# Will this change to a Trainium2 kernel pass its check?

The kernel runs 3 model parts in a row (eva02, sana, gemma270) on the 8 cores of one Trainium2 chip. It is written with Tile and Bass and kept as a source tree under src/, which a build step joins into one file. The check builds it, runs it in the instruction-level simulator with the race detector on, and compares the outputs with a reference. The source before the change passes.

## The change

~~~diff
--- a/src/eva02/attention.py
+++ b/src/eva02/attention.py
@@ -46,17 +46,17 @@
     s.pe.wait(*pr.read["val", 1])
     def between(r):
         if r == 1:
-            warm(4, 4)
+            warm(4, 2)
         mx.unit(4 + r // 2, r % 2, 3)
     end = mix.chunk(0, 2, rows, between)
     mx.prepare(1)
     s.pe.wait(*mix.s_read[0][0])
-    warm(0, 6)
+    warm(0, 2)
     rows = mx.rows(1, 6)
     mix.open(1, [])
     warm(7, 2)
     mix.divide(0, 2, end, on_act=False)
-    end = mix.chunk(1, 3, rows, between=lambda r: warm(7, 4) if r == 1 else None)
+    end = mix.chunk(1, 3, rows, between=lambda r: warm(7, 3) if r == 1 else None)
     warm(0, 8)
     for i in range(2):
         s.hold_all([mix.s_read[i][0], (s.pe, s.pe.n)], env.arena.pairs[i])
--- a/src/eva02/own_norm.py
+++ b/src/eva02/own_norm.py
@@ -48,23 +48,24 @@
         s.hold(s.act, a, t[f"a{i}"], ar.pairs[i // 2])
     expand(env, s, t)
     statistics(0)
+    statistics(1)
     ready = c.cast(s)
-    env.vec_n.transpose(s, c.ident, ready, 7)
-    biases(env, s, t)
-    statistics(1)
-    gains(env, s, t, 0, 3)
+    s.pe.wait(s.dve, ready)
     turn(0)
     statistics(2)
-    gains(env, s, t, 3, 5)
     turn(1)
     statistics(3)
-    gains(env, s, t, 5, 8)
+    env.vec_n.transpose(s, c.ident, ready, 7)
+    gains(env, s, t, 0, 2)
+    turn(2)
+    gains(env, s, t, 2, 4)
+    turn(3)
+    gains(env, s, t, 4, 8)
+    done = biases(env, s, t)
     table(env, s, t, 0)
-    turn(2)
     table(env, s, t, 1)
-    turn(3)
     nc.scalar.preload_act_table_set("natural_log_exp_and_others")
-    spin(nc, s, ar, 6, c.ident, t["expand"][:, 0, 0:512], 3, [])
+    spin(nc, s, ar, 6, c.ident, t["expand"][:, 0, 0:512], 3, [(s.dve, done)])
     s.uses(t["x4"], t["xh"], t["x_own"], t["w_gain"], t["bias"], env.rows.tile, t["angles"], t["expand"], t["trig"], ar.pairs[3], ar.pairs[2])
 def biases(env, s, t):
     nc, ar, v, w = env.nc, env.arena, env.vec_n, env.stream.peek(0)
@@ -77,8 +78,8 @@
             x = nc.tensor.matmul(ar.bank(6)[:, i:i + 1], w[:, i, k, :], t["bias16"][:, k:k + 1], start=k == 0, stop=k == 7)
     p = s.pe.sig(x)
     s.dve.wait(s.pe, p)
-    s.dve.sig(nc.vector.tensor_tensor(out=t["bias"][:], in0=ar.bank(6)[:, 0:3], in1=v.cols[:, 16:19], op=ADD))
     s.uses(t["bias16"], env.stream.slot(0))
+    return s.dve.sig(nc.vector.tensor_tensor(out=t["bias"][:], in0=ar.bank(6)[:, 0:3], in1=v.cols[:, 16:19], op=ADD))
 def gains(env, s, t, k0, k1):
     nc, v, w = env.nc, env.vec_n, env.stream.peek(0)
     s.act.wait_dma(*env.stream.landed(0))
@@ -97,6 +98,6 @@
     s.pe.wait(s.pool, env.expanded)
     for k in range(8):
         v = nc.tensor.transpose(ar.bank16(4 + i)[:, k * 128:k * 128 + 128], t["expand"][:, i, k * 128:k * 128 + 128], c.ident)
-    s.act.wait(s.pe, s.pe.sig(v))
-    s.act.sig(nc.scalar.copy(t["trig"][:, i], ar.bank16(4 + i)))
+    s.dve.wait(s.pe, s.pe.sig(v))
+    s.dve.sig(nc.vector.tensor_copy(t["trig"][:, i], ar.bank16(4 + i)))
 
~~~

## Review

The change reorders statistics, turns, gains, biases and table in src/eva02/own_norm.py and moves the trig copy from Activation to the vector engine. What does the file look like before the change?

~~~text
$ cat -n src/eva02/own_norm.py | sed -n '1,80p'
1	import concourse.bass as bass
2	from src.common.norm import RowNorm
3	from src.common.ops import ADD
4	from src.common.warm import spin
5	def loads(env, s, t, g):
6	    nc, c = env.nc, env.consts
7	    x = lambda q, i: q.dma_start(out=t["x4"][:, i], in_=g("x")[i * 128:i * 128 + 128, :]).then_inc(env.sem(f"x{i}"), 16)
8	    nc.scalar.preload_act_table_set("abs_reciprocal_sqrt_and_small")
9	    x(nc.sync, 0)
10	    c.load(nc.scalar)
11	    x(nc.scalar, 1)
12	    env.vec_n.load(s, nc.scalar, False)
13	    env.stream.pump(s, 1)
14	    x(nc.scalar, 2)
15	    odd = nc.gpsimd.partition_id() % 2
16	    for half in range(2):
17	        first = odd * 512 if half == 0 else 512 - odd * 512
18	        for i, n in enumerate(("cos", "sin")):
19	            src = g(n)[bass.ds(first, 512), :].rearrange("(t p) c -> p t c", p=128)
20	            nc.gpsimd.dma_start(out=t["angles"][:, i, half * 4:half * 4 + 4], in_=src).then_inc(env.sem("angles"), 16)
21	    x(nc.sync, 3)
22	    pid = nc.sync.partition_id()
23	    nc.sync.dma_start(out=t["x_own"][:], in_=g("x")[bass.ds(pid // 2 * 128, 128), :]).then_inc(env.sem("x_own"), 16)
24	    env.vec_a.load(s, nc.sync, True)
25	    env.rows.load(nc.sync)
26	    env.vec_b.load(s, nc.sync, True)
27	def run(env, s, t, g):
28	    nc, ar, c = env.nc, env.arena, env.consts
29	    loads(env, s, t, g)
30	    c.start(s)
31	    norms, xh_read = {}, {}
32	    def statistics(i):
33	        norms[i] = RowNorm(env, s, ("e_a", "e_a2")[i % 2], 1e-6)
34	        s.dve.wait_dma(env.sem(f"x{i}"), 16)
35	        for h in range(2):
36	            norms[i].chunk(t["x4"][:, i, h * 512:h * 512 + 512])
37	        norms[i].finish()
38	    def turn(i):
39	        xh = t["xh"][:, i % 2]
40	        if i > 1:
41	            s.dve.wait(s.pe, xh_read[i - 2])
42	        s.pe.wait(*norms[i].apply(xh, t["x4"][:, i]))
43	        for k in range(8):
44	            v = nc.tensor.transpose(ar.bank16(i)[:, k * 128:k * 128 + 128], xh[:, k * 128:k * 128 + 128], c.ident)
45	        xh_read[i] = s.pe.sig(v)
46	        s.act.wait(s.pe, xh_read[i])
47	        a = s.act.sig(nc.scalar.copy(t[f"a{i}"][:].rearrange("p k c -> p (k c)"), ar.bank16(i)))
48	        s.hold(s.act, a, t[f"a{i}"], ar.pairs[i // 2])
49	    expand(env, s, t)
50	    statistics(0)
51	    ready = c.cast(s)
52	    env.vec_n.transpose(s, c.ident, ready, 7)
53	    biases(env, s, t)
54	    statistics(1)
55	    gains(env, s, t, 0, 3)
56	    turn(0)
57	    statistics(2)
58	    gains(env, s, t, 3, 5)
59	    turn(1)
60	    statistics(3)
61	    gains(env, s, t, 5, 8)
62	    table(env, s, t, 0)
63	    turn(2)
64	    table(env, s, t, 1)
65	    turn(3)
66	    nc.scalar.preload_act_table_set("natural_log_exp_and_others")
67	    spin(nc, s, ar, 6, c.ident, t["expand"][:, 0, 0:512], 3, [])
68	    s.uses(t["x4"], t["xh"], t["x_own"], t["w_gain"], t["bias"], env.rows.tile, t["angles"], t["expand"], t["trig"], ar.pairs[3], ar.pairs[2])
69	def biases(env, s, t):
70	    nc, ar, v, w = env.nc, env.arena, env.vec_n, env.stream.peek(0)
71	    s.dve.wait(s.dve, v.ready)
72	    b16 = s.dve.sig(nc.vector.tensor_copy(t["bias16"][:], v.cols[:, 8:16]))
73	    s.pe.wait_dma(*env.stream.landed(0))
74	    s.pe.wait(s.dve, b16)
75	    for i in range(3):
76	        for k in range(8):
77	            x = nc.tensor.matmul(ar.bank(6)[:, i:i + 1], w[:, i, k, :], t["bias16"][:, k:k + 1], start=k == 0, stop=k == 7)
78	    p = s.pe.sig(x)
79	    s.dve.wait(s.pe, p)
80	    s.dve.sig(nc.vector.tensor_tensor(out=t["bias"][:], in0=ar.bank(6)[:, 0:3], in1=v.cols[:, 16:19], op=ADD))
~~~

Which files make up the source tree, so that the holder of semaphores, arena and vectors can be found?

~~~text
$ wc -l src/*
    1 src/NAME
  206 src/build.py
   26 src/common/arena.py
   30 src/common/consts.py
   25 src/common/env.py
   39 src/common/exchange.py
   48 src/common/lanes.py
   28 src/common/norm.py
    6 src/common/ops.py
   13 src/common/outputs.py
   16 src/common/rowbias.py
   73 src/common/stream.py
   31 src/common/turn.py
   34 src/common/vectors.py
    7 src/common/warm.py
   65 src/eva02/attention.py
   38 src/eva02/gate.py
   84 src/eva02/hidden.py
   26 src/eva02/layer.py
   13 src/eva02/loads.py
   77 src/eva02/mixing.py
   44 src/eva02/mlp_in.py
  101 src/eva02/own_norm.py
   39 src/eva02/plan.py
   59 src/eva02/project.py
   41 src/eva02/scores.py
   62 src/gemma270/attend.py
   27 src/gemma270/cache.py
   29 src/gemma270/hand.py
   28 src/gemma270/layer.py
   28 src/gemma270/leave.py
   12 src/gemma270/loads.py
   68 src/gemma270/mlp.py
   26 src/gemma270/plan.py
   49 src/gemma270/project.py
   16 src/gemma270/rms.py
   17 src/main.py
   76 src/sana/attend.py
   79 src/sana/enter.py
   62 src/sana/layer.py
   12 src/sana/loads.py
   73 src/sana/mlp.py
   21 src/sana/plan.py
   42 src/schedule.py
 1897 total
~~~

The lines showed that turn(i) writes t["a{i}"] and waits on xh_read, that biases ends with a vector write whose signal is dropped, and that gains follows biases. What do lines 81 to 101 show for gains, table and expand?

~~~text
$ cat -n src/eva02/own_norm.py | sed -n '78,101p'
78	    p = s.pe.sig(x)
79	    s.dve.wait(s.pe, p)
80	    s.dve.sig(nc.vector.tensor_tensor(out=t["bias"][:], in0=ar.bank(6)[:, 0:3], in1=v.cols[:, 16:19], op=ADD))
81	    s.uses(t["bias16"], env.stream.slot(0))
82	def gains(env, s, t, k0, k1):
83	    nc, v, w = env.nc, env.vec_n, env.stream.peek(0)
84	    s.act.wait_dma(*env.stream.landed(0))
85	    s.act.wait(s.dve, v.ready)
86	    for k in range(k0, k1):
87	        s.act.sig(nc.scalar.mul(t["w_gain"][:, :, k, :], w[:, :, k, :], v.cols[:, k:k + 1]))
88	def expand(env, s, t):
89	    nc = env.nc
90	    s.pool.wait_dma(env.sem("angles"), 64)
91	    ex = t["expand"][:].rearrange("p i (t h j two) -> p i t h j two", t=8, h=2, j=32)
92	    for i in range(2):
93	        for h in range(2):
94	            env.expanded = s.pool.sig(nc.gpsimd.tensor_copy(ex[:, i, :, h], t["angles"][:, i].unsqueeze(3).to_broadcast([128, 8, 32, 2])))
95	def table(env, s, t, i):
96	    nc, ar, c = env.nc, env.arena, env.consts
97	    s.pe.wait(s.pool, env.expanded)
98	    for k in range(8):
99	        v = nc.tensor.transpose(ar.bank16(4 + i)[:, k * 128:k * 128 + 128], t["expand"][:, i, k * 128:k * 128 + 128], c.ident)
100	    s.act.wait(s.pe, s.pe.sig(v))
101	    s.act.sig(nc.scalar.copy(t["trig"][:, i], ar.bank16(4 + i)))
~~~

The listing showed src/common/lanes.py with 48 lines. How are per-engine counters and DMA waits built there?

~~~text
$ cat -n src/common/lanes.py | sed -n '1,48p'
1	from contextlib import contextmanager
2	class Lane:
3	    def __init__(self, eng, sem):
4	        self.eng, self.sem, self.n, self.seen = eng, sem, 0, {}
5	    def sig(self, inst):
6	        inst.then_inc(self.sem, 1)
7	        self.n += 1
8	        return self.n
9	    def wait(self, other, n):
10	        if n > self.seen.get(id(other), 0):
11	            self.seen[id(other)] = n
12	            self.eng.wait_ge(other.sem, n)
13	    def wait_dma(self, sem, n):
14	        self.eng.wait_ge(sem, n)
15	class Section:
16	    def __init__(self, nc, sems):
17	        self.pe, self.act, self.dve, self.pool = (
18	            Lane(e, s) for e, s in zip((nc.tensor, nc.scalar, nc.vector, nc.gpsimd), sems)
19	        )
20	        self.done, self.all, self.late, self.norm_read = {}, [], [], {}
21	    def hold(self, lane, n, *tensors):
22	        self.done.setdefault((lane.sem, n), []).extend(t[:] for t in tensors)
23	    def hold_all(self, waits, *tensors):
24	        for w in waits:
25	            self.hold(*w, *tensors)
26	    def uses(self, *tensors):
27	        self.all.extend(tensors)
28	    def close(self):
29	        for tensor, given in self.late:
30	            if not given():
31	                self.hold(self.pe, self.pe.n, tensor)
32	        lanes = [x for x in (self.pe, self.act, self.dve, self.pool) if x.n]
33	        for x in lanes:
34	            self.hold(x, x.n, *self.all)
35	        return self.done
36	class Lanes:
37	    def __init__(self, tc):
38	        self.tc = tc
39	        self.sets = [[tc.alloc_semaphore(f"{e}{i}") for e in ("pe", "act", "dve", "pool")] for i in range(2)]
40	        self.turn = 0
41	    @contextmanager
42	    def section(self, name):
43	        s = Section(self.tc.nc, self.sets[self.turn])
44	        self.turn ^= 1
45	        done = {}
46	        with self.tc.tile_critical(name=name, done=done):
47	            yield s
48	            done.update(s.close())
~~~

The listing showed src/common/norm.py with 28 lines. Which tiles does RowNorm write, and does a second RowNorm before the first apply overwrite what apply reads?

~~~text
$ cat -n src/common/norm.py | sed -n '1,28p'
1	from src.common.ops import F32, FN, MULT, SUB
2	def scratch(arena, name, at):
3	    p = lambda n, w, o: arena.place(f"{name}_{n}", [128, w], F32, "consts", at + o)
4	    return {"st": p("st", 36, 0), "mv": p("mv", 2, 160), "rs": p("rs", 1, 192)}
5	class RowNorm:
6	    def __init__(self, env, s, site, eps):
7	        self.site = site
8	        self.nc, self.s, self.m, self.eps, self.n = env.tc.nc, s, env.norms[site], env.consts.eps[eps], 0
9	        s.uses(*self.m.values(), env.consts.small)
10	    def chunk(self, src, *ready):
11	        i, self.n = self.n, self.n + 1
12	        for w in ready:
13	            self.s.dve.wait(*w)
14	        if i == 0 and self.s.norm_read.get(self.site):
15	            self.s.dve.wait(*self.s.norm_read[self.site])
16	        self.last = self.s.dve.sig(self.nc.vector.bn_stats(out=self.m["st"][:, 6 * i:6 * i + 6], in_=src))
17	        return self.last
18	    def finish(self):
19	        nc, s, m = self.nc, self.s, self.m
20	        s.dve.wait(s.dve, self.last)
21	        a = s.dve.sig(nc.vector.bn_aggr(out=m["mv"][:], in_=m["st"][:, 0:6 * self.n]))
22	        s.act.wait(s.dve, a)
23	        self.ready = s.act.sig(nc.scalar.activation(out=m["rs"][:], in_=m["mv"][:, 1:2], func=FN.Abs_reciprocal_sqrt, bias=self.eps, scale=1.0))
24	    def apply(self, out, src):
25	        s, m = self.s, self.m
26	        s.dve.wait(s.act, self.ready)
27	        s.norm_read[self.site] = (s.act, self.ready)
28	        return s.dve, s.dve.sig(self.nc.vector.tensor_scalar(out=out, in0=src, scalar1=m["mv"][:, 0:1], scalar2=m["rs"][:, 0:1], op0=SUB, op1=MULT))
~~~

The listing showed src/common/vectors.py with 34 lines. Which bank does transpose use, what sets ready and what does it wait for?

~~~text
$ cat -n src/common/vectors.py | sed -n '1,34p'
1	from src.common.ops import BF16, F32
2	class Vectors:
3	    def __init__(self, tc, arena, name, at, entries):
4	        self.nc, self.arena, self.entries, self.col, n = tc.nc, arena, entries, {}, 0
5	        for key, vec in entries:
6	            self.col[key] = n
7	            n += -(-vec.shape[0] // 128)
8	        self.n = n
9	        self.rows = arena.place(name + "_rows", [128, 128], BF16, "consts", at + 512)
10	        self.cols = arena.place(name + "_cols", [128, 128], F32, "consts", at)
11	        self.landed, self.total = tc.alloc_semaphore(name), 0
12	    def load(self, s, queue, clear):
13	        if clear:
14	            queue.wait_ge(s.dve.sem, s.dve.sig(self.nc.vector.memset(self.rows[:], 0.0)))
15	        s.uses(self.rows)
16	        for key, vec in self.entries:
17	            at, full = self.col[key], vec.shape[0] // 128
18	            if full:
19	                queue.dma_start(out=self.rows[at:at + full, :], in_=vec[0:full * 128].rearrange("(k p) -> k p", p=128)).then_inc(self.landed, 16)
20	                self.total += 16
21	            if vec.shape[0] % 128:
22	                queue.dma_start(out=self.rows[at + full:at + full + 1, 0:vec.shape[0] % 128], in_=vec[full * 128:].unsqueeze(0)).then_inc(self.landed, 16)
23	                self.total += 16
24	    def transpose(self, s, ident, ready, bank):
25	        s.pe.wait_dma(self.landed, self.total)
26	        s.pe.wait(s.dve, max(ready, s.dve.n))
27	        ps = self.arena.bank16(bank)[:, 0:self.n]
28	        n = s.pe.sig(self.nc.tensor.transpose(ps, self.rows[0:self.n, :], ident[0:self.n, 0:self.n]))
29	        s.dve.wait(s.pe, n)
30	        s.uses(self.rows, self.cols)
31	        self.ready = s.dve.sig(self.nc.vector.tensor_copy(self.cols[:, 0:self.n], ps))
32	        return self.ready
33	    def __call__(self, key, k=0):
34	        return self.cols[:, self.col[key] + k:self.col[key] + k + 1]
~~~

The listing showed src/common/arena.py with 26 lines. How do banks and pairs map onto PSUM memory?

~~~text
$ cat -n src/common/arena.py | sed -n '1,26p'
1	from concourse import mybir
2	F32, BF16 = mybir.dt.float32, mybir.dt.bfloat16
3	SLOT, SLOTS = 7168, 14
4	SIZES = {"consts": 5952, "rows": 5120, "cache": 34816, "land": 19200, "work": 47296, "ring": SLOTS * SLOT}
5	REGIONS, TOTAL = {}, 0
6	for _name, _size in SIZES.items():
7	    REGIONS[_name] = (TOTAL, _size)
8	    TOTAL += _size
9	class Arena:
10	    def __init__(self, nc, ctx):
11	        self.nc, self.base = nc, -(-nc.sbuf_base // 64) * 64
12	        ctx.enter_context(nc.sbuf_tensor("arena", [128, TOTAL + 64], mybir.dt.uint8))
13	        self.pairs = [ctx.enter_context(nc.psum_tensor(f"pair{i}", [128, 1024], F32)) for i in range(4)]
14	    def place(self, name, shape, dtype, region, at):
15	        size = mybir.dt.size(dtype)
16	        for n in shape[1:]:
17	            size *= n
18	        start, length = REGIONS[region]
19	        assert at % 32 == 0 and at + size <= length, (name, region, at, size, length)
20	        return self.nc.alloc_sbuf_tensor_at(name, shape, dtype, offset=self.base + start + at)
21	    def place_all(self, plan):
22	        return {n: self.place(n, *p) for n, p in plan.items()}
23	    def bank(self, i):
24	        return self.pairs[i // 2][:, i % 2 * 512:i % 2 * 512 + 512]
25	    def bank16(self, i):
26	        return self.bank(i).bitcast(BF16)
~~~

The listing showed src/common/consts.py with 30 lines. Which engine writes the identity, and what does cast return?

~~~text
$ cat -n src/common/consts.py | sed -n '1,30p'
1	import numpy as np
2	from src.common.ops import BF16, F32
3	def tables():
4	    t = np.zeros((128, 2, 128), np.float32)
5	    t[:, 0, :] = np.eye(128)
6	    for i in range(0, 128, 2):
7	        t[i + 1, 1, i] = -1.0
8	        t[i, 1, i + 1] = 1.0
9	    return t
10	class Consts:
11	    def __init__(self, tc, arena):
12	        self.nc = tc.nc
13	        self.full = arena.place("tables_f", [128, 2, 128], F32, "consts", 0)
14	        self.half = arena.place("tables_b", [128, 3, 128], BF16, "consts", 1024)
15	        self.small = arena.place("small", [128, 8], F32, "consts", 1792)
16	        self.ident, self.rot, self.ones = (self.half[:, i, :] for i in range(3))
17	        self.eps = {1e-6: self.small[:, 0:1], 1e-5: self.small[:, 1:2]}
18	        self.landed = tc.alloc_semaphore("tables")
19	    def load(self, queue):
20	        queue.dma_start(out=self.full[:], in_=self.nc.inline_tensor(tables(), name="tables")[:, :, :]).then_inc(self.landed, 16)
21	    def start(self, s):
22	        nc = self.nc
23	        for v, ap in self.eps.items():
24	            nc.vector.memset(ap, v)
25	        nc.vector.memset(self.half[:, 2, :], 1.0)
26	    def cast(self, s):
27	        nc = self.nc
28	        s.dve.wait_dma(self.landed, 16)
29	        s.uses(self.full, self.half, self.small)
30	        return s.dve.sig(nc.vector.tensor_copy(self.half[:, 0:2, :], self.full[:]))
~~~

The listing showed src/common/warm.py with 7 lines. Which bank does spin write, and what do its waits do?

~~~text
$ cat -n src/common/warm.py | sed -n '1,7p'
1	def spin(nc, s, arena, bank, lhsT, rhs, n, ready):
2	    for w in ready:
3	        s.pe.wait(*w)
4	    width = rhs.shape[-1]
5	    for _ in range(n):
6	        v = nc.tensor.matmul(arena.bank(bank)[:, 0:width], lhsT, rhs, start=True, stop=True)
7	    return s.pe.sig(v)
~~~

The listing did not show the users of trig, bias and w_gain. Where in src/eva02 are they used?

~~~text
$ grep -rnE 'trig|"bias|w_gain|"expand|own_norm|"angles|x_own' src/eva02
src/eva02/layer.py:1:from src.eva02 import attention, gate, hidden, mlp_in, own_norm
src/eva02/layer.py:6:        own_norm.run(env, s, t, g)
src/eva02/project.py:11:        self.w = t["w_gain"]
src/eva02/project.py:24:        self.raw[u] = s.act.sig(nc.scalar.activation(out=out, in_=self.ar.bank(BANK[u]), func=FN.Identity, bias=self.t["bias"][:, i:i + 1], scale=1.0))
src/eva02/project.py:39:        a = s.pool.sig(nc.gpsimd.tensor_tensor(out=t["turn_a"][:, b], in0=raw, in1=t["trig"][:, 0, c5], op=MULT))
src/eva02/project.py:41:        m = s.dve.sig(nc.vector.tensor_tensor(out=t["turn_b"][:, b], in0=bank, in1=t["trig"][:, 1, c5], op=MULT))
src/eva02/plan.py:3:    "trig": ([128, 2, 1024], BF16, "work", 0),
src/eva02/plan.py:4:    "expand": ([128, 2, 1024], BF16, "work", 4096),
src/eva02/plan.py:5:    "angles": ([128, 2, 8, 32], BF16, "work", 8192),
src/eva02/plan.py:9:    "w_gain": ([128, 3, 8, 128], BF16, "work", 23552),
src/eva02/plan.py:14:    "x_own": ([128, 1024], BF16, "work", 39936),
src/eva02/plan.py:16:    "bias": ([128, 3], F32, "work", 44032),
src/eva02/plan.py:17:    "bias16": ([128, 8], BF16, "work", 44064),
src/eva02/attention.py:64:    names = ("a0", "a1", "a2", "a3", "b0", "b1", "b2", "b3", "w_gain", "bias", "raw", "trig", "turn_a", "turn_b", "qk", "val", "probs", "m_row", "max_part", "max_neg", "max_t", "recip", "mix")
src/eva02/own_norm.py:20:            nc.gpsimd.dma_start(out=t["angles"][:, i, half * 4:half * 4 + 4], in_=src).then_inc(env.sem("angles"), 16)
src/eva02/own_norm.py:23:    nc.sync.dma_start(out=t["x_own"][:], in_=g("x")[bass.ds(pid // 2 * 128, 128), :]).then_inc(env.sem("x_own"), 16)
src/eva02/own_norm.py:67:    spin(nc, s, ar, 6, c.ident, t["expand"][:, 0, 0:512], 3, [])
src/eva02/own_norm.py:68:    s.uses(t["x4"], t["xh"], t["x_own"], t["w_gain"], t["bias"], env.rows.tile, t["angles"], t["expand"], t["trig"], ar.pairs[3], ar.pairs[2])
src/eva02/own_norm.py:72:    b16 = s.dve.sig(nc.vector.tensor_copy(t["bias16"][:], v.cols[:, 8:16]))
src/eva02/own_norm.py:77:            x = nc.tensor.matmul(ar.bank(6)[:, i:i + 1], w[:, i, k, :], t["bias16"][:, k:k + 1], start=k == 0, stop=k == 7)
src/eva02/own_norm.py:80:    s.dve.sig(nc.vector.tensor_tensor(out=t["bias"][:], in0=ar.bank(6)[:, 0:3], in1=v.cols[:, 16:19], op=ADD))
src/eva02/own_norm.py:81:    s.uses(t["bias16"], env.stream.slot(0))
src/eva02/own_norm.py:87:        s.act.sig(nc.scalar.mul(t["w_gain"][:, :, k, :], w[:, :, k, :], v.cols[:, k:k + 1]))
src/eva02/own_norm.py:90:    s.pool.wait_dma(env.sem("angles"), 64)
src/eva02/own_norm.py:91:    ex = t["expand"][:].rearrange("p i (t h j two) -> p i t h j two", t=8, h=2, j=32)
src/eva02/own_norm.py:94:            env.expanded = s.pool.sig(nc.gpsimd.tensor_copy(ex[:, i, :, h], t["angles"][:, i].unsqueeze(3).to_broadcast([128, 8, 32, 2])))
src/eva02/own_norm.py:99:        v = nc.tensor.transpose(ar.bank16(4 + i)[:, k * 128:k * 128 + 128], t["expand"][:, i, k * 128:k * 128 + 128], c.ident)
src/eva02/own_norm.py:101:    s.act.sig(nc.scalar.copy(t["trig"][:, i], ar.bank16(4 + i)))
src/eva02/mlp_in.py:7:    s.pe.wait_dma(env.sem("x_own"), 16)
src/eva02/mlp_in.py:13:        nc.tensor.matmul(ar.bank(ch), c.ident, t["x_own"][:, c5], start=False, stop=False)
src/eva02/mlp_in.py:14:    spin(nc, s, ar, 2, c.ident, t["x_own"][:, 0:512], 6, [])
src/eva02/mlp_in.py:44:    s.uses(t["own"], t["x_own"], t["xh_m"], env.consts.half, env.vec_a.cols, env.rows.tile)
~~~

Lane.wait skips a wait already recorded in seen, RowNorm.apply waits on the rs signal and chunk waits through norm_read, Section.close holds tiles in uses at each lane's final count, Arena maps bank 6 to pair 3, spin waits on its ready list. Candidate hazards: trig and bias readers in the next section, bank 6 reuse, a cycle of waits, the warm counts. How does src/eva02/layer.py split the sections?

~~~text
$ cat -n src/eva02/layer.py | sed -n '1,26p'
1	from src.eva02 import attention, gate, hidden, mlp_in, own_norm
2	from src.gemma270 import cache
3	def run(env, t, ex):
4	    section, g = env.lanes.section, lambda n: env.ins["eva02_" + n]
5	    with section("e_norm") as s:
6	        own_norm.run(env, s, t, g)
7	    for i in range(4):
8	        ex.to_partner(f"h{i}", t[f"b{i}"][:], t[f"a{i}"][:])
9	    with section("e_attention") as s:
10	        attention.run(env, s, t)
11	    ex.swap("mix", t["own"][:], t["mix"][:])
12	    env.stream.settle()
13	    with section("e_out") as s:
14	        mlp_in.run(env, s, t)
15	    ex.to_partner("h_mlp", t["h2T_par"][:], t["h2T"][:])
16	    env.stream.settle()
17	    with section("e_gate") as s:
18	        gate.run(env, s, t)
19	    ex.to_partner("stats", t["stat_par"][:], t["stat"][:])
20	    env.stream.settle()
21	    with section("e_down") as s:
22	        s.hold_all(cache.turn_keys(env, s, t, 0, [2, 3], lanes=(s.act, s.dve)), env.arena.pairs[1])
23	        loads = hidden.down_partner(env, s, t)
24	    ex.to_partner("part", t["part_in"][:], t["part_out"][:])
25	    env.stream.settle()
26	    return loads
~~~

The reads showed e_norm and e_attention as separate sections and one signal per spin. Each dependent vector read in own_norm.py has its wait. What does the check report for the changed kernel?

## Verdict

1. The change delays vec_n.transpose, gains and biases, moves the trig copy to the vector engine and lowers three warm counts.
2. Identity: PE formerly got it through vec_n.transpose. Now s.pe.wait(s.dve, ready) precedes turn(0). Closed.
3. Norm scratch: statistics(2) still follows turn(0), and statistics(3) follows turn(1). The sites alternate, and norm.py lines 15, 20 and 26 keep the waits. xh reuse keeps own_norm.py line 41. Closed.
4. vec_n.cols: gains waits for v.ready on line 85 and biases on line 71, both after the transpose. Closed.
5. Bank 6: the vector engine reads it for bias, then spin overwrites it. Formerly later apply waits covered this; now spin waits for done, the count of that read. Closed.
6. Trig: PE writes banks 4 and 5, and the vector copy waits for its signal. Readers in project.py lines 39 and 41 are in the next section; own_norm.py line 68 and lanes.py lines 32 to 34 hold trig, bias, w_gain and pairs 2 and 3 at the final count of each lane. Closed.
7. Cycle: PE runs turns 0 and 1, vector transpose, turns 2 and 3, biases, tables. The vector and Activation orders match it. No cycle.
8. Each warm call still signals once, and its bank order is unchanged. The kernel likely passes.

Forecast: passes.

## The check

~~~text
tile_stack_eva02_sana_gemma270.py: 42 modules, 1735 lines
Relative error of output 0 in the simulator: 4.780e-03
Relative error of output 1 in the simulator: 4.270e-03
Relative error of output 2 in the simulator: 5.762e-03
1 passed
~~~

## What the pass rests on

The check passed with relative errors 4.780e-03, 4.270e-03 and 5.762e-03. The wait of spin on done carries the most weight, since after the bias matmuls PE waits in table for the pool engine on line 97 of the old own_norm.py and for no vector count. Does the check report an unordered pair on bank 6 once that wait is gone?

The ready list [(s.dve, done)] makes PE wait for the vector tensor_tensor in biases, which reads bank 6 for t["bias"], before spin overwrites bank 6 from column 0. In the old order the apply waits of turn came after biases and covered this pair. Now turn(3) lies ahead of biases, and the table calls between make PE wait for the pool engine, not the vector engine. Without the list nothing orders the vector read of bank 6 before the PE write, so the race detector should report that pair.

~~~diff
--- a/src/eva02/own_norm.py
+++ b/src/eva02/own_norm.py
@@ -65,7 +65,7 @@
     table(env, s, t, 0)
     table(env, s, t, 1)
     nc.scalar.preload_act_table_set("natural_log_exp_and_others")
-    spin(nc, s, ar, 6, c.ident, t["expand"][:, 0, 0:512], 3, [(s.dve, done)])
+    spin(nc, s, ar, 6, c.ident, t["expand"][:, 0, 0:512], 3, [])
     s.uses(t["x4"], t["xh"], t["x_own"], t["w_gain"], t["bias"], env.rows.tile, t["angles"], t["expand"], t["trig"], ar.pairs[3], ar.pairs[2])
 def biases(env, s, t):
     nc, ar, v, w = env.nc, env.arena, env.vec_n, env.stream.peek(0)
~~~

The build should succeed, and the check should fail with a PsumBankConflict from the race detector in e_norm: the PE matmul of spin writes bank 6, in pair3, unordered with the vector read in biases.

~~~text
tile_stack_eva02_sana_gemma270.py: 42 modules, 1735 lines
E   concourse.bass_interp.WorkerRaceCondition: Worker process crashed during simulation: 1 (exit code 1), 2 (exit code 1), 3 (exit code 1), 4 (exit code 1), 5 (exit code 1), 6 (exit code 1), 7 (exit code 1), 8 (exit code 1)
E   Worker 1 raised bass_rust.PsumBankConflict: PSUM bank conflict (core 0): PE WRITE(pair3) and the earlier DVE READ(pair3) both use PSUM bank 6, partitions 0-31, and nothing orders them: the earlier instruction is DVE instruction #25 and engine PE is only synchronized with DVE instructions through #24. Two engines may not access one 2048-byte PSUM bank within the same 32-partition quadrant at the same time, reads included and whether or not their bytes overlap (here partitions 0-127 on DVE and 0-127 on PE): the bank is one single-ported RAM per partition and the hardware does not arbitrate. On trn2 the NEFF runs to completion and NRT reports TRAINIUM_NC_ERROR_TYPE_PSUM_COLLISION (NRT_EXEC_COMPLETED_WITH_ERR, code 1004), a colliding read can return corrupted data and a colliding Activation or DVE write is mostly dropped; measured for every pairing of a PE write, an Activation read or write and a DVE read or write in one block, clean across quadrants and across banks. Order the two with a semaphore wait, or put them on different banks. (neuron-cc's scheduler fences such pairs, in a p
E   Prior Instruction I-438 : DVE TensorTensor wait:S[pe0]>=6 out=[dt.float32@timed_kernel/bias_152_set:[[3, 128], [1, 3]]] in=[dt.float32@pair3_set:[[1024, 128], [1, 3]], dt.float32@timed_kernel/vec_n_cols_112_set+16:[[128, 128], [1, 3]]] op=AluOpType.add  update:S[dve0]++1 layer=timed_kernel
E   Current Instruction I-461 :  PE Matmult out=[dt.float32@pair3_set:[[1024, 128], [1, 512]]] in=[dt.bfloat16@timed_kernel/expand_140_set:[[2048, 128], [1, 512]], dt.bfloat16@timed_kernel/tables_b_109_set:[[384, 128], [1, 128]]] start_tensor_calc=True stop_tensor_calc=True tile_size=(128, 128) tile_position=(0, 0)  layer=timed_kernel
E   Prior READ AP: PhysicalAccessPattern(ap=[[1024, 128], [1, 3]], offset=0, dtype=dt.float32, dynamic_ap_info=None, memref='pair3', memsetref='pair3_set', shape_register=None, bass_ap=None)
E   Current WRITE AP: PhysicalAccessPattern(ap=[[1024, 128], [1, 512]], offset=0, dtype=dt.float32, dynamic_ap_info=None, memref='pair3', memsetref='pair3_set', shape_register=None, bass_ap=None)
E   Prior Instruction Traceback:
E     File "test_sim_stack_eva02_sana_gemma270.py", line 1161, in test_tile_stack_eva02_sana_gemma270
E       _rtest()
E     File "test_sim_stack_eva02_sana_gemma270.py", line 867, in test_tile_stack_eva02_sana_gemma270
E       _ret = tile_stack_eva02_sana_gemma270_kernel(tc, ins, outs)
E     File "src/main.py:17, in tile_stack_eva02_sana_gemma270_kernel
E       schedule__run(common_env__Env(tc, common_arena__Arena(tc.nc, ctx), ins), outs)
E     File "src/schedule.py:34, in schedule__run
E       sana_layer__enter_section(env, t, ex, eva02_layer__run(env, t, ex))
E     File "src/eva02/layer.py:6, in eva02_layer__run
E       eva02_own_norm__run(env, s, t, g)
E     File "src/eva02/own_norm.py:64, in eva02_own_norm__run
E       done = eva02_own_norm__biases(env, s, t)
E     File "src/eva02/own_norm.py:82, in eva02_own_norm__biases
E       return s.dve.sig(nc.vector.tensor_tensor(out=t["bias"][:], in0=ar.bank(6)[:, 0:3], in1=v.cols[:, 16:19], op=common_ops__ADD))
E   Current Instruction Traceback:
E     File "test_sim_stack_eva02_sana_gemma270.py", line 1161, in test_tile_stack_eva02_sana_gemma270
E       _rtest()
E     File "test_sim_stack_eva02_sana_gemma270.py", line 867, in test_tile_stack_eva02_sana_gemma270
E       _ret = tile_stack_eva02_sana_gemma270_kernel(tc, ins, outs)
E     File "src/main.py:17, in tile_stack_eva02_sana_gemma270_kernel
E       schedule__run(common_env__Env(tc, common_arena__Arena(tc.nc, ctx), ins), outs)
E     File "src/schedule.py:34, in schedule__run
E       sana_layer__enter_section(env, t, ex, eva02_layer__run(env, t, ex))
E     File "src/eva02/layer.py:6, in eva02_layer__run
E       eva02_own_norm__run(env, s, t, g)
E     File "src/eva02/own_norm.py:68, in eva02_own_norm__run
E       common_warm__spin(nc, s, ar, 6, c.ident, t["expand"][:, 0, 0:512], 3, [])
E     File "src/common/warm.py:6, in common_warm__spin
E       v = nc.tensor.matmul(arena.bank(bank)[:, 0:width], lhsT, rhs, start=True, stop=True)
E   (The other workers' errors are in this exception's `raised`, and on stderr.)
1 failed
~~~

## Why

In src/eva02/own_norm.py the change moves biases behind turn(3), so the vector-engine read of bank 6 in pair3 that fills t["bias"] now comes after the last apply. The changed spin overwrites bank 6 on PE and first waits for done, the count of that read. The changed kernel passed; with only that wait removed, every worker crashed, and Worker 1 reported PsumBankConflict: the PE write met DVE instruction #25, while PE was synchronized only through #24. The runs do not isolate the other reordering, the trig copy on the vector engine or the lower warm counts. To carry away: in both passing versions a PE wait on a vector count covering the bias read stood before the spin on bank 6, through later apply waits before the change and done after it; the version without one failed.

Read before the verdict: src/eva02/own_norm.py:1-80, src/eva02/own_norm.py:78-101, src/common/lanes.py:1-48, src/common/norm.py:1-28, src/common/vectors.py:1-34, src/common/arena.py:1-26, src/common/consts.py:1-30, src/common/warm.py:1-7, src/eva02/layer.py:1-26.
